# Will this change to a Trainium2 kernel pass its check?

The kernel runs 3 model parts in a row (switch, bloom560, glmedge) on the 8 cores of one Trainium2 chip. It is written with Tile and Bass and kept as a source tree under src/, which a build step joins into one file. The check builds it, runs it in the instruction-level simulator with the race detector on, and compares the outputs with a reference. The source before the change passes.

## The change

~~~diff
--- a/src/bloom/inputs.py
+++ b/src/bloom/inputs.py
@@ -3,8 +3,9 @@
 from src.common.linear import accumulate
 from src.common.stream import Load, matrix
 BL_LOADS = [
-    Load("bl_wo", "bl.qkv", matrix("bloom560_w_o"), 4),
-    Load("bl_up", "experts", matrix("bloom560_w_up"), 2),
+    Load("bl_wo", "experts", matrix("bloom560_w_o"), 4),
+    Load("bl_up", "experts", matrix("bloom560_w_up"), 2, (0, 6)),
+    Load("bl_up", "bl.qkv", matrix("bloom560_w_up"), 2, (6, 8)),
     Load("bl_down", "bl.qkv", matrix("bloom560_w_down"), 4, (0, 8)),
     Load("bl_down", "bl.proj", matrix("bloom560_w_down"), 4, (8, 16)),
 ]
--- a/src/bloom/plan.py
+++ b/src/bloom/plan.py
@@ -7,7 +7,7 @@
     Slot("bl_tail", (3, KQ, 128), "sw.norm", "sw.proj"),
     Slot("bl_ga", (2, KQ), "sw.norm", "sw.proj"),
     Slot("bl_ba", (2, KQ), "sw.norm", "sw.proj"),
-    Slot("bl_wo", (8, D), "bl.qkv", "bl.proj"),
+    Slot("bl_wo", (8, D), "sw.proj", "bl.proj"),
     Slot("bl_up", (KD, FH), "sw.proj", "bl.up"),
     Slot("bl_down", (KF, D), "bl.qkv", "bl.down"),
     Slot("bl_fold", (2, KQ, 128), "sw.proj", "sw.proj", "f32"),
--- a/src/glm/inputs.py
+++ b/src/glm/inputs.py
@@ -4,7 +4,8 @@
 from src.common.stream import Load, matrix
 from src.glm.config import FC, KH
 GL_LOADS = [
-    Load("gl_gate", "bl.qkv", matrix("glmedge_w_gate"), 4),
+    Load("gl_gate", "bl.qkv", matrix("glmedge_w_gate"), 4, (0, 8)),
+    Load("gl_gate", "bl.up", matrix("glmedge_w_gate"), 4, (8, 16)),
     Load("gl_up", "bl.up", matrix("glmedge_w_up"), 4),
     Load("gl_down", "bl.up", matrix("glmedge_w_down"), 2),
 ]
--- a/src/schedule.py
+++ b/src/schedule.py
@@ -62,9 +62,9 @@
     env.vec.turn(LATE, late, "v_late")
     sw_route.busiest(env, t)
     sw_route.setup(env, t)
-    keep_warm(env, 6)
+    keep_warm(env, 12)
     sw_project.project_out(env, t)
-    first = sw_experts.one_round(env, t, meanwhile=lambda: bl_inputs.fold(env, b))
+    first = sw_experts.one_round(env, t, meanwhile=lambda: (keep_warm(env, 10), bl_inputs.fold(env, b)))
     env.enter("sw.combine")
     bl_inputs.load_rows(env, b)
     sw_combine.more_rounds(env, t)
@@ -82,19 +82,20 @@
     env.enter("bl.attn")
     bl_attend.attend(env, b, meanwhile=rest_of_v)
     bl_attend.swap(env, b)
-    keep_warm(env, 12)
+    keep_warm(env, 20)
     env.enter("bl.proj")
     bl_project.project_out(env, b)
     env.enter("bl.up")
-    bl_mlp.up(env, b, meanwhile=lambda i: i % 4 == 3 and gl_inputs.fold(env, i // 4))
+    bl_mlp.up(env, b, meanwhile=lambda i: i >= 14 and i % 2 == 0 and gl_inputs.fold(env, (i - 14) // 2))
     env.enter("bl.down")
     bl_mlp.down(env, b, meanwhile=lambda: gl_inputs.fold_rest(env))
 def glm(env):
     b, g = env.b, env.g
     gl_output.clear(env, g)
     env.enter("gl.prep")
+    keep_warm(env, 12)
     gl_prep.prepare(env, b, g)
-    keep_warm(env, 16)
+    keep_warm(env, 26)
     env.enter("gl.hidden")
     gl_hidden.hidden(env, g)
     env.enter("gl.down")
~~~

## Review

The change moves the bl_wo load and parts of the bl_up and gl_gate loads to other stages, lengthens bl_wo's slot to begin at sw.proj, adds keep_warm calls and shifts the folds. Which files make up src, so the slot placement and the load streams can be located?

~~~text
$ wc -l src/*
    1 src/NAME
   32 src/bloom/attend.py
   11 src/bloom/config.py
   59 src/bloom/inputs.py
   34 src/bloom/mlp.py
   49 src/bloom/norm.py
   45 src/bloom/plan.py
   25 src/bloom/project.py
   55 src/bloom/qkv.py
  206 src/build.py
   64 src/common/arena.py
  108 src/common/attention.py
   38 src/common/consts.py
   26 src/common/env.py
   73 src/common/exchange.py
   15 src/common/kinds.py
   32 src/common/linear.py
   18 src/common/norms.py
    5 src/common/order.py
   27 src/common/plan.py
   17 src/common/routes.py
   41 src/common/stream.py
    7 src/common/transpose.py
   29 src/common/vectors.py
    9 src/glm/config.py
   12 src/glm/down.py
   25 src/glm/hidden.py
   24 src/glm/inputs.py
   15 src/glm/output.py
   21 src/glm/plan.py
   27 src/glm/prep.py
   15 src/main.py
  103 src/schedule.py
   33 src/switch/attend.py
   16 src/switch/combine.py
   14 src/switch/config.py
   55 src/switch/experts.py
   43 src/switch/inputs.py
   55 src/switch/plan.py
   21 src/switch/project.py
   63 src/switch/qkv.py
   51 src/switch/route.py
 1619 total
~~~

How do the Load ranges and the "experts" window drive the weight stream in src/common/stream.py?

~~~text
$ cat -n src/common/stream.py | sed -n '1,41p'
1	from dataclasses import dataclass
2	from typing import Callable
3	from src.common.kinds import P
4	from src.common.order import after
5	RING = 6
6	@dataclass
7	class Load:
8	    slot: str
9	    window: str
10	    source: Callable
11	    step: int
12	    part: tuple = (0, None)
13	def matrix(name, tile=None):
14	    def source(env):
15	        w = env.ins[name]
16	        w = w[:, :] if tile is None else w[tile, :, :]
17	        return w.rearrange("(k p) c -> p k c", p=P)
18	    return source
19	class Stream:
20	    def __init__(self, env, loads):
21	        self.env, self.loads, self.tiles, self.turn = env, loads, {}, 0
22	        self.sems = [env.tc.alloc_semaphore(f"stream{i}") for i in range(RING)]
23	    def group(self, tiles, dmas, behind=None):
24	        sem = self.sems[self.turn % RING]
25	        self.turn += 1
26	        with self.env.tc.tile_critical(name="loads", done={(sem, 16 * len(dmas)): tiles}) as section:
27	            for dst, src in dmas:
28	                self.env.nc.sync.dma_start(out=dst, in_=src).then_inc(sem, 16)
29	        if behind is not None:
30	            after(self.env, section, behind)
31	    def open(self, window, behind=None):
32	        for load in self.loads:
33	            if load.window == window:
34	                src = load.source(self.env)
35	                if load.slot not in self.tiles:
36	                    self.tiles[load.slot] = self.env.sb(load.slot)
37	                dst, (first, last) = self.tiles[load.slot], load.part
38	                steps = [slice(k, k + load.step) for k in range(first, last or src.shape[1], load.step)]
39	                self.group([dst], [(dst[:, k, :], src[:, k, :]) for k in steps], behind)
40	    def __getitem__(self, slot):
41	        return self.tiles[slot]
~~~

Stream.open at stream.py lines 31 to 39 issues one group per Load, with one semaphore of six in rotation and an optional behind dependency. Where does the slot window place bytes, and what does the allocator check in arena.py?

~~~text
$ cat -n src/common/arena.py | sed -n '1,64p'
1	from dataclasses import dataclass
2	from math import prod
3	from concourse import mybir
4	from src.common.kinds import BF16, F32, P
5	SBUF_BYTES = 212_863 // 32 * 32
6	SIZE = {"bf16": 2, "f32": 4, "i32": 4}
7	BANKS = {"wide": (0, 2, 2), "mid": (4, 1, 2), "low": (6, 1, 2)}
8	BANK_BYTES = 2048
9	@dataclass
10	class Slot:
11	    name: str
12	    shape: tuple
13	    first: str
14	    last: str
15	    dtype: str = "bf16"
16	    bufs: int = 1
17	    parts: int = P
18	    @property
19	    def bytes(self):
20	        return -(-prod(self.shape) * SIZE[self.dtype] // 32) * 32
21	def place(slots, order):
22	    at = {stage: i for i, stage in enumerate(order)}
23	    spans = {s.name: (at[s.first], at[s.last]) for s in slots}
24	    assert len(spans) == len(slots), "two slots have one name"
25	    placed, offsets = [], {}
26	    for s in sorted(slots, key=lambda s: (spans[s.name][0] - spans[s.name][1], -s.bytes * s.bufs)):
27	        a, b = spans[s.name]
28	        taken = sorted((o, o + n) for o, n, c, d in placed if c <= b and a <= d)
29	        off = 0
30	        for lo, hi in taken:
31	            if off + s.bytes * s.bufs <= lo:
32	                break
33	            off = max(off, hi)
34	        assert off + s.bytes * s.bufs <= SBUF_BYTES, f"{s.name}: {off} + {s.bytes * s.bufs} bytes do not fit"
35	        placed.append((off, s.bytes * s.bufs, a, b))
36	        offsets[s.name] = off
37	    return offsets
38	class Arena:
39	    def __init__(self, env, slots, order):
40	        self.slots = {s.name: s for s in slots}
41	        self.offsets = place(slots, order)
42	        self.types = {"bf16": BF16, "f32": F32, "i32": mybir.dt.int32}
43	        self.pool = env.stack.enter_context(env.tc.tile_pool(name="arena", bufs=1))
44	        self.banks = env.stack.enter_context(env.tc.psum_pool(name="banks", bufs=1))
45	        self.order, self.now, self.count = list(order), 0, 0
46	    def enter(self, stage):
47	        self.now += 1
48	        assert self.order[self.now - 1] == stage, f"stage {stage} is out of order"
49	    def sbuf(self, name):
50	        s = self.slots[name]
51	        now = self.order[self.now - 1]
52	        live = self.order[self.order.index(s.first):self.order.index(s.last) + 1]
53	        assert now in live, f"{name} lives in {live}, not in {now}"
54	        self.count += 1
55	        return self.pool.tile(
56	            [s.parts, *s.shape], self.types[s.dtype], name=f"{name}_{self.count}", tag=name, bufs=s.bufs,
57	            offset=self.offsets[name])
58	    def psum(self, name, shape, dtype):
59	        first, banks, bufs = BANKS[name]
60	        self.count += 1
61	        assert prod(shape[1:]) * (4 if dtype == F32 else 2) <= banks * BANK_BYTES
62	        return self.banks.tile(
63	            shape, dtype, name=f"{name}_{self.count}", tag=name, bufs=bufs, offset=first * BANK_BYTES,
64	            padded_shape=[P, banks * BANK_BYTES // (4 if dtype == F32 else 2)] if len(shape) == 2 else None)
~~~

src/bloom/plan.py sets bl_wo's stages. Which BL slots are live from sw.proj to bl.proj, and what shapes and kinds do they have?

~~~text
$ cat -n src/bloom/plan.py | sed -n '1,45p'
1	from src.bloom.config import D, FH, KD, KF, KQ, SPAN
2	from src.common.arena import Slot
3	BL_SLOTS = [
4	    Slot("bl_wq", (KQ, 128), "sw.norm", "bl.qkv"),
5	    Slot("bl_wk", (KQ, 128), "sw.norm", "bl.qkv"),
6	    Slot("bl_wv", (KQ, 128), "sw.norm", "bl.attn"),
7	    Slot("bl_tail", (3, KQ, 128), "sw.norm", "sw.proj"),
8	    Slot("bl_ga", (2, KQ), "sw.norm", "sw.proj"),
9	    Slot("bl_ba", (2, KQ), "sw.norm", "sw.proj"),
10	    Slot("bl_wo", (8, D), "bl.qkv", "bl.proj"),
11	    Slot("bl_up", (KD, FH), "sw.proj", "bl.up"),
12	    Slot("bl_down", (KF, D), "bl.qkv", "bl.down"),
13	    Slot("bl_fold", (2, KQ, 128), "sw.proj", "sw.proj", "f32"),
14	    Slot("bl_bq", (1,), "sw.proj", "bl.attn", "f32"),
15	    Slot("bl_bk", (1,), "sw.proj", "bl.attn", "f32"),
16	    Slot("bl_bv", (1,), "sw.proj", "bl.attn", "f32"),
17	    Slot("bl_slope_raw", (2,), "sw.qkv", "bl.attn"),
18	    Slot("bl_slope", (2,), "sw.qkv", "bl.attn", "f32"),
19	    Slot("bl_gap_raw", (SPAN,), "sw.qkv", "sw.attn", "i32"),
20	    Slot("bl_bias", (2, SPAN), "sw.qkv", "bl.attn", "f32"),
21	    Slot("bl_bo", (D,), "sw.combine", "bl.proj"),
22	    Slot("bl_bdown", (D,), "sw.combine", "bl.down"),
23	    Slot("bl_x", (D,), "bl.norm", "bl.proj", "f32"),
24	    Slot("bl_stats", (4, 6), "sw.combine", "bl.proj", "f32"),
25	    Slot("bl_agg", (2,), "sw.combine", "bl.proj", "f32"),
26	    Slot("bl_rstd", (1,), "sw.combine", "bl.proj", "f32"),
27	    Slot("bl_xh", (D,), "bl.norm", "bl.proj"),
28	    Slot("bl_ht", (KQ, 128), "bl.norm", "bl.qkv"),
29	    Slot("bl_hall0", (8, 2, 128), "bl.norm", "bl.qkv"),
30	    Slot("bl_hall1", (8, 2, 128), "bl.norm", "bl.qkv"),
31	    Slot("bl_hall2", (8, 2, 128), "bl.norm", "bl.attn"),
32	    *(Slot(f"bl_{name}{n}", (512,), "bl.qkv", "bl.attn") for name in "qk" for n in range(2)),
33	    *(Slot(f"bl_v{n}", (4, 128), "bl.qkv", "bl.attn") for n in range(2)),
34	    Slot("bl_mix_t", (8, 128), "bl.attn", "bl.proj"),
35	    Slot("bl_mix_in", (8, 128), "bl.attn", "bl.proj"),
36	    Slot("bl_x2", (D,), "bl.proj", "bl.down", "f32"),
37	    *(Slot(f"bl_pair{who}", (KD, 128), "bl.proj", "bl.up") for who in range(2)),
38	    *(Slot(f"bl_hid{who}", (KF, 128), "bl.up", "bl.down") for who in range(2)),
39	    Slot("bl_theirs", (D,), "bl.down", "bl.down"),
40	    Slot("bl_from", (D,), "bl.proj", "bl.down"),
41	    Slot("bl_y1", (D,), "bl.down", "gl.down"),
42	    Slot("bl_y1_every", (8, D), "bl.up", "gl.out"),
43	    Slot("bl_sums", (2,), "bl.down", "gl.prep", "f32"),
44	    Slot("bl_sq", (D // 2,), "bl.down", "bl.down", bufs=2),
45	]
~~~

arena.py place() sorts by span length then size and takes the first gap, asserting a fit in SBUF_BYTES; bl_wo changes its span, so every later placement may move. Which switch slots are live in sw.proj and sw.combine, and how large are they?

~~~text
$ cat -n src/switch/plan.py | sed -n '1,55p'
1	from src.common.arena import Slot
2	from src.switch.config import BIAS_A, BIAS_B, D, EXPERTS, F, KD, KF, SLOTS, STACK
3	SLOT_COLS = EXPERTS * SLOTS
4	SW_SLOTS = [
5	    Slot("sw_x", (8, D), "sw.norm", "sw.norm"),
6	    Slot("sw_sq", (D,), "sw.norm", "sw.norm", bufs=2),
7	    Slot("sw_ss", (2,), "sw.norm", "sw.norm", "f32", bufs=4),
8	    Slot("sw_xs", (D,), "sw.norm", "sw.norm", bufs=3),
9	    Slot("sw_ht", (KD, 1024), "sw.norm", "sw.attn"),
10	    Slot("sw_raw_w", (KD, 192), "sw.norm", "sw.qkv", bufs=3),
11	    Slot("sw_ga", (KD,), "sw.norm", "sw.norm"),
12	    Slot("sw_wq", (KD, 128), "sw.norm", "sw.qkv"),
13	    Slot("sw_wk", (KD, 128), "sw.norm", "sw.qkv"),
14	    Slot("sw_wv", (KD, 128), "sw.norm", "sw.attn"),
15	    Slot("sw_bias_a", (BIAS_A,), "sw.norm", "sw.attn"),
16	    Slot("sw_bias_b", (BIAS_B,), "sw.norm", "sw.attn"),
17	    Slot("sw_q", (1024,), "sw.qkv", "sw.attn"),
18	    Slot("sw_qb", (512,), "sw.qkv", "sw.attn"),
19	    Slot("sw_k", (1024,), "sw.qkv", "sw.attn"),
20	    Slot("sw_v", (8, 128), "sw.attn", "sw.attn"),
21	    Slot("sw_mix_t", (8, 128), "sw.norm", "sw.proj"),
22	    Slot("sw_mix_in", (8, 128), "sw.attn", "sw.proj"),
23	    Slot("sw_wo", (8, D), "sw.norm", "sw.proj"),
24	    Slot("sw_own", (D,), "sw.norm", "sw.proj"),
25	    Slot("sw_gm", (D,), "sw.norm", "sw.proj"),
26	    Slot("sw_x2", (D,), "sw.proj", "sw.combine", "f32"),
27	    Slot("sw_sq2", (D // 2,), "sw.proj", "sw.proj", bufs=2),
28	    Slot("sw_sums", (2,), "sw.proj", "sw.proj", "f32"),
29	    Slot("sw_ss2", (1,), "sw.proj", "sw.proj", "f32"),
30	    Slot("sw_h2", (D,), "sw.proj", "sw.combine"),
31	    Slot("sw_gates", (8, EXPERTS), "sw.norm", "sw.combine"),
32	    Slot("sw_gown", (EXPERTS,), "sw.norm", "sw.combine"),
33	    Slot("sw_each", (EXPERTS,), "sw.proj", "sw.combine"),
34	    Slot("sw_by_core", (16,), "sw.proj", "sw.combine"),
35	    Slot("sw_mask", (8, EXPERTS), "sw.proj", "sw.combine"),
36	    Slot("sw_mown", (EXPERTS,), "sw.proj", "sw.combine"),
37	    Slot("sw_most", (2,), "sw.proj", "sw.combine", "f32"),
38	    Slot("sw_rounds", (1,), "sw.proj", "sw.combine", "i32"),
39	    Slot("sw_pos", (EXPERTS,), "sw.proj", "sw.combine", "f32"),
40	    Slot("sw_pick", (SLOT_COLS,), "sw.proj", "sw.combine"),
41	    Slot("sw_gpick", (STACK, 128), "sw.proj", "sw.combine"),
42	    Slot("sw_gpick_t", (STACK, 128), "sw.proj", "sw.combine"),
43	    Slot("sw_gpick_t_more", (STACK, 128), "sw.combine", "sw.combine"),
44	    Slot("sw_out", (8, KD * SLOTS), "sw.proj", "sw.combine"),
45	    Slot("sw_in", (8, KD * SLOTS), "sw.proj", "sw.combine"),
46	    Slot("sw_gate", (KD, F), "sw.norm", "sw.combine"),
47	    Slot("sw_up", (KD, F), "sw.norm", "sw.combine"),
48	    Slot("sw_down", (KF, D), "sw.norm", "sw.combine"),
49	    Slot("sw_hid", (KF, SLOT_COLS), "sw.proj", "sw.combine"),
50	    Slot("sw_act", (SLOT_COLS,), "sw.proj", "sw.combine", "f32", bufs=2),
51	    *(Slot(f"sw_back{j}", (D,), "sw.proj", "sw.combine") for j in range(STACK)),
52	    *(Slot(f"sw_home{j}", (D,), "sw.proj", "sw.combine") for j in range(STACK)),
53	    *(Slot(f"sw_home_more{j}", (D,), "sw.combine", "sw.combine") for j in range(STACK)),
54	    Slot("sw_y0", (D,), "sw.combine", "bl.qkv"),
55	]
~~~

The same placement needs the glm slots, among them gl_gate, gl_up and gl_down. In which stages do these slots live, and how large are they?

~~~text
$ cat -n src/glm/plan.py | sed -n '1,21p'
1	from src.common.arena import Slot
2	from src.glm.config import D, FC, HALF_D, KD, KF, OUT
3	GL_SLOTS = [
4	    Slot("gl_gate", (KD, FC), "bl.qkv", "gl.hidden"),
5	    Slot("gl_up", (KD, FC), "bl.up", "gl.hidden"),
6	    Slot("gl_down", (KF, D), "bl.up", "gl.down"),
7	    Slot("gl_fold", (FC,), "bl.up", "bl.down", "f32", bufs=3),
8	    Slot("gl_pick", (128,), "sw.norm", "gl.down"),
9	    Slot("gl_ss", (1,), "gl.prep", "gl.prep", "f32"),
10	    Slot("gl_a", (HALF_D,), "gl.prep", "gl.prep"),
11	    *(Slot(f"gl_at{half}", (4, 64), "gl.prep", "gl.prep") for half in range(2)),
12	    *(Slot(f"gl_all{half}", (2, 4 * 64), "bl.up", "gl.prep") for half in range(2)),
13	    *(Slot(f"gl_ht{half}", (4, 128), "gl.prep", "gl.hidden") for half in range(2)),
14	    Slot("gl_act", (FC // 2,), "gl.hidden", "gl.hidden", "f32", bufs=2),
15	    Slot("gl_hid", (FC,), "gl.hidden", "gl.down"),
16	    Slot("gl_hid_t", (KF, 128), "gl.hidden", "gl.down"),
17	    Slot("gl_part", (D,), "gl.down", "gl.out"),
18	    Slot("gl_parts", (8, OUT), "bl.down", "gl.out"),
19	    Slot("gl_sum", (OUT,), "gl.out", "gl.out"),
20	    Slot("gl_y", (8, OUT), "bl.down", "gl.out"),
21	]
~~~

The shapes in the plans use constants such as D, KD, FH, KF, KQ, SPAN and STACK. What values do the config files and kinds give them?

~~~text
$ grep -rnE '^[A-Z_0-9, ]+ = ' src
src/main.py:3:ALL = ("core_a", "core_b", "hbm")
src/main.py:4:PAIR = ("core_a", "core_b")
src/bloom/config.py:1:D = 1024
src/bloom/config.py:2:KD = D // 128
src/bloom/config.py:3:NEW = 768
src/bloom/config.py:4:KQ = NEW // 128
src/bloom/config.py:5:TAIL = (D - NEW) // KQ
src/bloom/config.py:6:F = 4096
src/bloom/config.py:7:FH = F // 2
src/bloom/config.py:8:KF = FH // 128
src/bloom/config.py:9:EPS = 1e-5
src/bloom/config.py:10:SPAN = 1024
src/bloom/config.py:11:MASKED = -1.0e30
src/bloom/inputs.py:5:BL_LOADS = [
src/bloom/plan.py:3:BL_SLOTS = [
src/bloom/attend.py:5:ORDER = (1, 3, 2, 7, 6, 5, 4, 0)
src/bloom/qkv.py:5:PARTS = 3
src/bloom/qkv.py:6:KP = KQ // PARTS
src/switch/experts.py:5:COLS = EXPERTS * SLOTS
src/switch/experts.py:6:HALF = SLOTS // STACK
src/switch/config.py:1:TOKENS = 1024
src/switch/config.py:2:D = 768
src/switch/config.py:3:KD = D // 128
src/switch/config.py:4:HEADS = 12
src/switch/config.py:5:F = 1536
src/switch/config.py:6:KF = F // 128
src/switch/config.py:7:EXPERTS = 8
src/switch/config.py:8:EPS = 1e-6
src/switch/config.py:9:SLOTS = 32
src/switch/config.py:10:ROUNDS = 4
src/switch/config.py:11:STACK = 2
src/switch/config.py:12:BIAS_A = 1920
src/switch/config.py:13:BIAS_B = 1408
src/switch/config.py:14:ROW = 2047
src/switch/inputs.py:5:SW_LOADS = [
src/switch/route.py:3:FAR = 4096.0
src/switch/project.py:5:HALF = D // 2
src/switch/plan.py:3:SLOT_COLS = EXPERTS * SLOTS
src/switch/plan.py:4:SW_SLOTS = [
src/schedule.py:26:ORDER = ["sw.norm", "sw.qkv", "sw.attn", "sw.proj", "sw.combine", "bl.norm", "bl.qkv", "bl.attn", "bl.proj", "bl.up",
(79 lines in all)
~~~

The constant list did not show glm/config.py. What do gl_inputs.fold and fold_rest read, and from which tile do they take the gate rows?

~~~text
$ cat -n src/glm/inputs.py | sed -n '1,24p'
1	import concourse.bass as bass
2	from src.common.consts import EXP_LN
3	from src.common.kinds import ALU
4	from src.common.stream import Load, matrix
5	from src.glm.config import FC, KH
6	GL_LOADS = [
7	    Load("gl_gate", "bl.qkv", matrix("glmedge_w_gate"), 4),
8	    Load("gl_up", "bl.up", matrix("glmedge_w_up"), 4),
9	    Load("gl_down", "bl.up", matrix("glmedge_w_down"), 2),
10	]
11	def load_small(env, g):
12	    g["pick"] = env.sb("gl_pick")
13	    env.nc.gpsimd.tensor_copy(out=g["pick"][:], in_=env.consts.odd[:, bass.ds(448 - env.pid * 64, 128)])
14	def fold(env, i):
15	    nc, w, gain, k = env.nc, env.w["gl_gate" if i < KH else "gl_up"], env.vec["glmedge_g_m"], i % KH
16	    tail = env.sb("gl_fold")
17	    nc.scalar.mul(out=tail[:], in_=w[:, k + KH, :], mul=gain[:, k + KH:k + KH + 1])
18	    nc.vector.scalar_tensor_tensor(out=w[:, k, :], in0=w[:, k, :], scalar=gain[:, k:k + 1], in1=tail[:], op0=ALU.mult,
19	                                   op1=ALU.add)
20	    assert FC == 768
21	def fold_rest(env):
22	    for i in range(KH, 2 * KH):
23	        fold(env, i)
24	    env.nc.scalar.preload_act_table_set(EXP_LN)
~~~

What are D, FC, KD, KF, KH and OUT in src/glm/config.py?

~~~text
$ cat -n src/glm/config.py | sed -n '1,9p'
1	D = 2048
2	HALF_D = 1024
3	KD = D // 128
4	KH = KD // 2
5	F = 6144
6	FC = F // 8
7	KF = FC // 128
8	OUT = D // 8
9	EPS = 1e-6
~~~

The fold now runs from bl_mlp.up at i of 14 and above, in steps of two, where formerly i modulo 4 equal to 3 decided. How often is meanwhile called in bloom/mlp.py, and behind which matmul does the bl.up window open?

~~~text
$ cat -n src/bloom/mlp.py | sed -n '1,34p'
1	from src.bloom.config import D, KD, KF
2	from src.common.exchange import pair_send
3	from src.common.kinds import ACT, ALU, F32, P
4	from src.common.linear import accumulate, evacuate, halves
5	from src.common.norms import sum_squares
6	def up(env, b, meanwhile):
7	    nc = env.nc
8	    b["hid"] = [env.sb(f"bl_hid{who}") for who in range(2)]
9	    for who in range(2):
10	        for f in range(KF):
11	            ps = env.ps("mid" if f % 2 else "low", [P, P], F32)
12	            first = accumulate(env, ps[:], (
13	                (env.w["bl_up"][:, k, f * P:(f + 1) * P], b["pair"][who][:, k, :]) for k in range(KD)))
14	            if who == 0 and f == KF // 2:
15	                env.w.open("bl.up", first)
16	            nc.scalar.activation(out=b["hid"][who][:, f, :], in_=ps[:], func=ACT.Gelu_apprx_tanh,
17	                                 bias=env.vec["bloom560_b_up"][:, f:f + 1])
18	            meanwhile(who * KF + f)
19	def down(env, b, meanwhile):
20	    nc = env.nc
21	    b["theirs"], b["from"], b["y1"], b["sums"] = (env.sb("bl_" + n) for n in ("theirs", "from", "y1", "sums"))
22	    def share(who, n):
23	        return ((b["hid"][who][:, f, :], env.w["bl_down"][:, f, n * 512:(n + 1) * 512]) for f in range(KF))
24	    def send(ps, n):
25	        evacuate(env, b["theirs"][:, n * 512:(n + 1) * 512], ps[:], "act" if n else "dve")
26	    def keep(ps, n):
27	        part = slice(n * 512, (n + 1) * 512)
28	        nc.vector.tensor_tensor(out=b["y1"][:, part], in0=ps[:], in1=b["x2"][:, part], op=ALU.add)
29	        sum_squares(env, b["sums"][:, n:n + 1], b["y1"][:, part], env.sb("bl_sq")[:])
30	    halves(env, D, lambda ps, n: accumulate(env, ps[:], share(1, n)), send)
31	    pair_send(env, b["from"][:], b["theirs"][:])
32	    meanwhile()
33	    nc.gpsimd.tensor_tensor(out=b["x2"][:], in0=b["x2"][:], in1=b["from"][:], op=ALU.add)
34	    halves(env, D, lambda ps, n: accumulate(env, ps[:], share(0, n)), keep)
~~~

up calls meanwhile(0..31) with KF 16, while KH is 8, so the new fold index runs from 0 to 8. Fold index 8 picks gl_up row 0 and fold_rest begins at KH, 8, again. Which rows of gl_gate and gl_up does hidden contract with, and does row 0 of gl_up enter?

~~~text
$ cat -n src/glm/hidden.py | sed -n '1,25p'
1	from src.common.kinds import ACT, ALU, F32, P
2	from src.common.linear import evacuate
3	from src.common.transpose import transpose_blocks
4	from src.glm.config import FC, KF, KH
5	HALF = FC // 2
6	def hidden(env, g):
7	    nc = env.nc
8	    ps = {(name, n): env.ps("low" if n else "mid", [P, HALF], F32) for n in range(2) for name in ("gate", "up")}
9	    def product(name, n, ks):
10	        for k in ks:
11	            nc.tensor.matmul(ps[name, n][:], lhsT=g["ht"][k // 4][:, k % 4, :],
12	                             rhs=env.w["gl_" + name][:, k, n * HALF:(n + 1) * HALF], start=k == 0, stop=k == KH - 1)
13	    for n in range(2):
14	        for name in ("gate", "up"):
15	            product(name, n, range(4))
16	    hid, g["hid_t"] = env.sb("gl_hid"), env.sb("gl_hid_t")
17	    for n in range(2):
18	        for name in ("gate", "up"):
19	            product(name, n, range(4, 8))
20	        act, part = env.sb("gl_act"), slice(n * HALF, (n + 1) * HALF)
21	        nc.scalar.activation(out=act[:], in_=ps["gate", n][:], func=ACT.Silu)
22	        nc.vector.tensor_tensor(out=hid[:, part], in0=act[:], in1=ps["up", n][:], op=ALU.mult)
23	    for n in range(2):
24	        flipped = transpose_blocks(env, "wide", hid[:, n * HALF:(n + 1) * HALF], KF // 2)
25	        evacuate(env, g["hid_t"][:, n * 3:n * 3 + 3, :], flipped[:], "act" if n else "dve")
~~~

Row 0 of gl_up enters the up sum of both halves, at k 0 (hidden.py lines 11 to 15). place() gives bl_wo no byte of a slot that shares a stage with it; the other slots come from src/common/plan.py. Which Slot lines stand outside the plans already opened?

~~~text
$ cat -n src/common/plan.py | sed -n '1,27p'
1	from src.common.arena import Slot
2	from src.common.vectors import LATE, count
3	COMMON_SLOTS = [
4	    Slot("c_ident", (128,), "sw.norm", "gl.out"),
5	    Slot("c_mirror", (128,), "sw.norm", "sw.attn"),
6	    Slot("c_warm", (512,), "sw.norm", "gl.out"),
7	    Slot("c_before", (128,), "sw.norm", "sw.combine"),
8	    Slot("c_block", (128,), "sw.norm", "sw.combine"),
9	    Slot("c_raw", (128,), "sw.norm", "sw.norm", "i32"),
10	    Slot("c_count", (128,), "sw.norm", "sw.combine", "f32"),
11	    Slot("c_eps0", (1,), "sw.norm", "gl.prep", "f32"),
12	    Slot("c_eps1", (1,), "sw.norm", "gl.prep", "f32"),
13	    Slot("v_late_rows", (128,), "sw.norm", "sw.proj"),
14	    Slot("v_late", (count(LATE),), "sw.proj", "gl.prep", "f32"),
15	    Slot("c_odd", (576,), "sw.norm", "gl.prep"),
16	]
17	def attention_slots(layer):
18	    stage = f"{layer}.attn"
19	    return [
20	        Slot(f"{layer}_at_s", (1024,), stage, stage, "f32", bufs=3),
21	        Slot(f"{layer}_at_p", (1024,), stage, stage, bufs=3),
22	        Slot(f"{layer}_at_pt", (8, 128), stage, stage, bufs=3),
23	        Slot(f"{layer}_at_top", (1,), stage, stage, "f32", bufs=4),
24	        Slot(f"{layer}_at_sum", (2,), stage, stage, "f32", bufs=4),
25	        Slot(f"{layer}_at_inv", (2,), stage, stage, "f32", bufs=4),
26	        Slot(f"{layer}_at_mix", (128,), stage, stage, bufs=2),
27	    ]
~~~

The concern left is the fold count: does gl_up row 0, folded at i 30 and again in fold_rest, make the outputs differ from the reference?

## Verdict

1. The change moves bl_wo to the experts window, splits bl_up and gl_gate, adds warm-up matmuls and reschedules the GLM fold.
2. Memory: place() (arena.py 28-34) separates slots sharing a stage. Summed from the printed slots in that order, the longer bl_wo fits and the tallest stack (gl_fold, bl_hid, then bl_pair) stays below 212,832 bytes. Closed.
3. Loads: the second gl_gate half opens at f 8 of the first half of up, before the first fold at i 14. Closed.
4. Fold, the main risk: up calls meanwhile(0..31), as KF is 16. The old condition gave indices 0..7. The new one accepts 14, 16, ..., 30: nine calls, indices 0..8. KH is 8, so index 8 folds gl_up row 0 in place (glm/inputs.py 15-19). fold_rest (line 22) starts at 8 and folds it again. hidden.py 11-12 multiplies that row, so y is likely wrong.

Forecast: wrong values.

## The check

~~~text
tile_stack_switch_bloom560_glmedge.py: 40 modules, 1457 lines
Relative error of output 0 in the simulator: 3.939e-03
Relative error of output 1 in the simulator: 6.661e-03
Relative error of output 2 in the simulator: 8.329e-02
E   AssertionError: relative error 8.329145e-02 > 2e-2 in output 2
E   assert 0.08329145403168164 < 0.02
1 failed
~~~

## Finding the cause

The answer is yes for output 2: its relative error of 8.329e-02 exceeds 2e-2, while 0 and 1 stay at 3.939e-03 and 6.661e-03. Which lines write each output, and how does the changed fold condition stand?

~~~text
$ grep -rnE 'outs\[|gl_inputs\.fold' src
src/switch/combine.py:16:    to_root(env, every, t["y0"], env.outs[0][:, :].rearrange("(r p) d -> r p d", r=8))
src/schedule.py:89:    bl_mlp.up(env, b, meanwhile=lambda i: i >= 14 and i % 2 == 0 and gl_inputs.fold(env, (i - 14) // 2))
src/schedule.py:91:    bl_mlp.down(env, b, meanwhile=lambda: gl_inputs.fold_rest(env))
src/glm/output.py:15:    to_root(env, y, total, env.outs[2][:, :].rearrange("t (r n) -> t r n", r=8), last=True)
src/glm/prep.py:22:    home = (env.sb("bl_y1_every"), b["y1"], env.outs[1][:, :].rearrange("(r p) d -> p r d", r=8))
~~~

Those lines show that glm/output.py line 15 names output 2, prep.py line 22 output 1, combine.py line 16 output 0, and that schedule.py line 89 has no upper bound on i. Does bounding i below 30 bring output 2 within 2e-2?

The check names output 2, written at src/glm/output.py line 15, with relative error 8.329e-02 against 2e-2; outputs 0 and 1 are within the limit. The changed src/schedule.py line 89 calls gl_inputs.fold for i = 14, 16, ..., 30, because bloom/mlp.py line 18 passes who * KF + f, which is 0 to 31. That gives nine indices, 0 to 8. KH is 8, so glm/inputs.py line 16 maps index 8 to gl_up row 0, which line 19 folds in place. fold_rest at line 22 then starts at 8 and folds row 0 again, so row 8 times its gain is added twice and row 0 is scaled twice by its gain. hidden.py line 12 reads that row.

~~~diff
--- a/src/schedule.py
+++ b/src/schedule.py
@@ -86,7 +86,7 @@
     env.enter("bl.proj")
     bl_project.project_out(env, b)
     env.enter("bl.up")
-    bl_mlp.up(env, b, meanwhile=lambda i: i >= 14 and i % 2 == 0 and gl_inputs.fold(env, (i - 14) // 2))
+    bl_mlp.up(env, b, meanwhile=lambda i: 14 <= i < 30 and i % 2 == 0 and gl_inputs.fold(env, (i - 14) // 2))
     env.enter("bl.down")
     bl_mlp.down(env, b, meanwhile=lambda: gl_inputs.fold_rest(env))
 def glm(env):
~~~

Folds run at i = 14 to 28, indices 0 to 7, and fold_rest covers 8 to 15 once each. Output 2 likely falls below 2e-2, outputs 0 and 1 likely stay near 3.9e-03 and 6.7e-03, and the check likely passes.

~~~text
tile_stack_switch_bloom560_glmedge.py: 40 modules, 1457 lines
Relative error of output 0 in the simulator: 3.939e-03
Relative error of output 1 in the simulator: 6.661e-03
Relative error of output 2 in the simulator: 7.819e-03
1 passed
~~~

## Why

In src/schedule.py line 89 the changed condition let i be 14, 16, ..., 30, since bloom/mlp.py line 18 passes 0 to 31, so gl_inputs.fold received indices 0 to 8. KH is 8, so index 8 folded row 0 of gl_up in place, and fold_rest, whose range starts at KH, folded that row again before hidden.py line 12 used it. Output 2 failed with relative error 8.329e-02 against 2e-2. Bounding i below 30, the sole edit, dropped the call at i 30 and brought output 2 to 7.819e-03, with outputs 0 and 1 unchanged, which bears the mechanism out.

The source before the change and the version that passed gave fold each index from 0 to 15 once across up and fold_rest, while the failing version gave index 8 twice.

Read before the verdict: src/common/stream.py:1-41, src/common/arena.py:1-64, src/bloom/plan.py:1-45, src/switch/plan.py:1-55, src/glm/plan.py:1-21, src/glm/inputs.py:1-24, src/glm/config.py:1-9, src/bloom/mlp.py:1-34, src/glm/hidden.py:1-25, src/common/plan.py:1-27.
